# Will this change to a Trainium2 kernel pass its check?

The kernel runs 3 model parts in a row (nemotron, olmoe, olmo) on the 8 cores of one Trainium2 chip. It is written with Tile and Bass and kept as a source tree under src/, which a build step joins into one file. The check builds it, runs it in the instruction-level simulator with the race detector on, and compares the outputs with a reference. The source before the change passes.

## The change

~~~diff
--- a/src/olmoe/loads.py
+++ b/src/olmoe/loads.py
@@ -1,10 +1,10 @@
 from src.common.stream import BESIDE, cut, rows_of
 from src.olmoe.config import HL, KT, XC, XT
 AHEAD = 2
-def qkv_loads(L, names):
+def qkv_loads(L):
     loads = []
-    for n in names:
-        some, L.w[n] = cut(L.sb.w_qkv, n, rows_of(L.ins[n], KT), [KT])
+    for n, sizes in (("w_q", [KT]), ("w_k", [KT // 2, KT // 2]), ("w_v", [KT])):
+        some, L.w[n] = cut(L.sb.w_qkv, n, rows_of(L.ins[n], KT), sizes)
         loads += some
     return loads
 def out_loads(L):
@@ -25,10 +25,13 @@
         loads += some
         L.w["w_down"].append(rows)
     return loads
+def load_first(L, behind):
+    L.w = {}
+    loads = qkv_loads(L)
+    L.stream.load("e_first", loads[:2], behind)
+    L.ahead = loads[2:]
 def load_ahead(L, behind):
-    L.w = {}
-    loads = qkv_loads(L, ("w_q", "w_k", "w_v")) + out_loads(L) + half_loads(L, 0, "w_gate")
-    L.stream.load("e_ahead", loads, behind)
+    L.stream.load("e_ahead", L.ahead + out_loads(L) + half_loads(L, 0, "w_gate"), behind)
 def load_down_ahead(L):
     L.w["w_down"] = []
     L.stream.load("e_down_ahead", down_loads(L, L.sb.w_down_ahead, range(AHEAD)))
--- a/src/schedule.py
+++ b/src/schedule.py
@@ -59,7 +59,7 @@
     room = (*n_down.make_room(n), e.x, *e_attend.make_room(e))
     with n.xchg.block("sum", room, n_down.TRANSFERS + 1, own_sends=True):
         n_down.send_next(n)
-        e_loads.load_ahead(e, n.xchg.sent(n.parts))
+        e_loads.load_first(e, n.xchg.sent(n.parts))
         n_finish.own_centers(n, e.ownsel)
         n_finish.open_next(n)
         n_down.below_next(n)
@@ -67,6 +67,7 @@
         rest = n_down.Rest(n)
         enter("n.finish")
         n_finish.sum_next(n, e.x, e.rowsel)
+        e_loads.load_ahead(e, n.xchg.sent(e.x))
         e_prepare.spread_input_gain(e)
         rest.add_right(range(9))
         rest.add_below(range(9))
~~~

## Review

The diff splits the OLMoE load-ahead into load_first and load_ahead. What does the whole of src/olmoe/loads.py do with cut, L.stream.load and L.w before the change?

~~~text
$ cat -n src/olmoe/loads.py | sed -n '1,70p'
1	from src.common.stream import BESIDE, cut, rows_of
2	from src.olmoe.config import HL, KT, XC, XT
3	AHEAD = 2
4	def qkv_loads(L, names):
5	    loads = []
6	    for n in names:
7	        some, L.w[n] = cut(L.sb.w_qkv, n, rows_of(L.ins[n], KT), [KT])
8	        loads += some
9	    return loads
10	def out_loads(L):
11	    loads, L.w["w_o"] = cut(L.sb.w_o, "wo", L.ins["w_o"].rearrange("(h p) c -> p h c", h=HL), [HL])
12	    return loads
13	def half_loads(L, c, name):
14	    area = {(1, "w_gate"): L.sb.gate_1, (1, "w_up"): L.sb.up_1}.get((c, name), L.sb.half_0)
15	    loads = []
16	    for e in range(XC):
17	        half = L.ins[name][e].rearrange("(c p j) f -> c p j f", c=2, j=8)[c]
18	        some, L.w[name, e, c] = cut(area, f"{name}{e}_{c}", half, [8])
19	        loads += some
20	    return loads
21	def down_loads(L, area, experts):
22	    loads = []
23	    for x in experts:
24	        some, rows = cut(area, f"wd{x}", rows_of(L.ins["w_down"][x], 4), [4] if x < XT - 1 else [2, 2], BESIDE)
25	        loads += some
26	        L.w["w_down"].append(rows)
27	    return loads
28	def load_ahead(L, behind):
29	    L.w = {}
30	    loads = qkv_loads(L, ("w_q", "w_k", "w_v")) + out_loads(L) + half_loads(L, 0, "w_gate")
31	    L.stream.load("e_ahead", loads, behind)
32	def load_down_ahead(L):
33	    L.w["w_down"] = []
34	    L.stream.load("e_down_ahead", down_loads(L, L.sb.w_down_ahead, range(AHEAD)))
35	def load_down(L):
36	    L.stream.load("e_down", down_loads(L, L.sb.w_down, range(AHEAD, XT)))
37	def load_rest(L):
38	    L.stream.load("e_rest", half_loads(L, 0, "w_up"))
~~~

The file shows load_ahead resets L.w, cuts w_q, w_k, w_v, w_o and the first half of w_gate, and issues one L.stream.load named e_ahead with a behind argument. How do cut, rows_of and the stream's load in src/common/stream.py place tiles, group the transfers, and use behind and the name?

~~~text
$ cat -n src/common/stream.py | sed -n '1,80p'
1	from typing import Any, NamedTuple
2	from src.common.base import BF16, KIB
3	from src.common.order import hold, let_go
4	BESIDE = 2 * KIB
5	class Load(NamedTuple):
6	    tile: Any
7	    source: Any
8	    part: Any = None
9	    piece: int | None = None
10	    def start(self, queue):
11	        kw = {} if self.piece is None else {"max_dma_last_dim": self.piece}
12	        return queue.dma_start(out=self.tile[:] if self.part is None else self.part, in_=self.source, **kw)
13	def cut(area, name, source, sizes, piece=None):
14	    loads, slices, at = [], [], 0
15	    for n in sizes:
16	        tile = area.tile([source.shape[0], n, *source.shape[2:]], BF16, f"{name}_{at}")
17	        loads.append(Load(tile, source[:, at : at + n], piece=piece))
18	        slices += [tile[:, i] for i in range(n)]
19	        at += n
20	    return loads, slices
21	def rows_of(weight, k):
22	    return weight.rearrange("(p k) n -> p k n", k=k)
23	class Stream:
24	    LANES = 8
25	    def __init__(self, tc):
26	        self.tc, self.nc = tc, tc.nc
27	        self.lanes = [tc.alloc_semaphore(f"lane{k}") for k in range(self.LANES)]
28	        self.loads, self.last = 0, {}
29	    def load(self, name, loads, after=()):
30	        done, count = {}, {}
31	        with self.tc.tile_critical(name=f"load_{name}", done=done) as section:
32	            for load in loads:
33	                lane = self.lanes[self.loads % self.LANES]
34	                self.loads += 1
35	                if before := count.get(lane, 0):
36	                    self.nc.sync.wait_ge(lane, before)
37	                count[lane] = before + 16
38	                load.start(self.nc.sync).then_inc(lane, 16)
39	                done[lane, count[lane]] = [load.tile]
40	                self.last[lane] = load.tile
41	        for one in after:
42	            hold(self.tc, section, one, "DMA engines reserved for an exchange")
43	    def single(self, load, beside=()):
44	        inst = load.start(self.nc.sync)
45	        for one in beside:
46	            let_go(self.tc, inst, one, "they write other partitions")
47	    def small(self, name, loads):
48	        sem = self.tc.alloc_semaphore(f"small_{name}")
49	        tiles = list({id(load.tile): load.tile for load in loads}.values())
50	        with self.tc.tile_critical(name=f"small_{name}", done={(sem, 16 * len(loads)): tiles}):
51	            for load in loads:
52	                load.start(self.nc.scalar).then_inc(sem, 16)
53	    def landed(self):
54	        return list(self.last.values())
~~~

stream.py lines 13 to 42 show that each size becomes its own tile, that lanes rotate over eight semaphores, that counts restart at 0 in each section, and that behind becomes a hold on the section. What stands around the two new places in src/schedule.py?

~~~text
$ cat -n src/schedule.py | sed -n '1,80p'
1	from src.common.base import BF16
2	from src.common.layer import Layer
3	from src.common.pe import keep_warm
4	from src.nemotron import down as n_down
5	from src.nemotron import finish as n_finish
6	from src.nemotron import loads as n_loads
7	from src.nemotron.attend import attend as n_attend
8	from src.nemotron.config import NEXT_D, NEXT_T
9	from src.nemotron.plan import BANKS as N_BANKS
10	from src.nemotron.project import project as n_project
11	from src.nemotron.start import start as n_start
12	from src.nemotron.up import expand as n_expand
13	from src.olmo import finish as o_finish
14	from src.olmo import loads as o_loads
15	from src.olmo import prepare as o_prepare
16	from src.olmo import qkv as o_qkv
17	from src.olmo.config import B, D
18	from src.olmo.mlp import mlp
19	from src.olmo.plan import BANKS as O_BANKS
20	from src.olmo.project import project as o_project
21	from src.olmo.scores import all_scores, early_keys
22	from src.olmo.values import mix
23	from src.olmoe import attend as e_attend
24	from src.olmoe import finish as e_finish
25	from src.olmoe import loads as e_loads
26	from src.olmoe import prepare as e_prepare
27	from src.olmoe.down import down as e_down
28	from src.olmoe.experts import expand as e_expand
29	from src.olmoe.experts import gather as e_gather
30	from src.olmoe.overflow import overflow
31	from src.olmoe.plan import BANKS as E_BANKS
32	from src.olmoe.rows import TRANSFERS, make_room, rows, share
33	WARM_SUMS, WARM_X2 = 5, 4
34	def run(p):
35	    n = Layer(p, "nemotron", p.outs[0], N_BANKS, warm_cols=128)
36	    e = Layer(p, "olmoe", p.outs[1], E_BANKS)
37	    o = Layer(p, "olmo", p.outs[2], O_BANKS)
38	    nemotron(p.arena.enter, n, e)
39	    olmoe(p.arena.enter, n, e, o)
40	    olmo(p.arena.enter, n, e, o, p)
41	def nemotron(enter, n, e):
42	    enter("n.start")
43	    n_start(n)
44	    enter("n.attend")
45	    n_attend(n)
46	    enter("n.project")
47	    sent = n_project(n)
48	    enter("n.up")
49	    n_loads.load_second(n, [sent])
50	    n.c.fill_rest()
51	    e_prepare.load_small_inputs(e)
52	    e_prepare.make_constants(e)
53	    n_finish.make_selectors(n)
54	    n_expand(n)
55	    enter("n.down")
56	    e_prepare.finish_constants(e)
57	    n_finish.fill_selectors(n)
58	    e.x = e.sb.x.tile([NEXT_T, NEXT_D], BF16, "e_x")
59	    room = (*n_down.make_room(n), e.x, *e_attend.make_room(e))
60	    with n.xchg.block("sum", room, n_down.TRANSFERS + 1, own_sends=True):
61	        n_down.send_next(n)
62	        e_loads.load_ahead(e, n.xchg.sent(n.parts))
63	        n_finish.own_centers(n, e.ownsel)
64	        n_finish.open_next(n)
65	        n_down.below_next(n)
66	        keep_warm(e, WARM_SUMS)
67	        rest = n_down.Rest(n)
68	        enter("n.finish")
69	        n_finish.sum_next(n, e.x, e.rowsel)
70	        e_prepare.spread_input_gain(e)
71	        rest.add_right(range(9))
72	        rest.add_below(range(9))
73	        rest.move_out()
74	        enter("e.attend")
75	        e_attend.start(e)
76	        e_attend.attend(e, rest.send)
77	def olmoe(enter, n, e, o):
78	    n_finish.store_next(n, e.x)
79	    enter("e.rows")
80	    with e.xchg.block("rows", make_room(e), TRANSFERS, own_sends=True):
~~~

Lines 60 to 76 of src/schedule.py, read with the diff, show the "sum" exchange block opening before both loads, with enter("n.finish") now between them and load_ahead held behind n.xchg.sent(e.x). The meaning of sent and block is still unseen. Which lines of src/ name xchg, sent or own_sends, and which file holds the exchange?

~~~text
$ grep -rnE 'def sent|\.sent\(|own_sends|def block|class .*xch|class Exch|xchg' src
src/nemotron/down.py:67:        L.xchg.scatter(flat(L.parts_below), flat(L.part_below), "R (h S a) f -> S (R h a) f", sizes={"h": 2})
src/nemotron/norm2.py:20:        L.xchg.received(one, L.x2_all[n].tile)
src/nemotron/norm2.py:29:        accumulate(L.nc, out, pairs, start=k == 0, each=L.xchg.reader(L.part), skip_group_check=True)
src/nemotron/project.py:16:    with L.xchg.block("x2", (first.tile, last.tile, L.part, L.x2_rows), 5):
src/nemotron/project.py:29:        each = L.xchg.reader(L.mix_all[h].tile)
src/nemotron/project.py:51:    L.xchg.gather(L.part[:], hilo[:], "R p a f -> S (R p) a f")
src/nemotron/project.py:60:        L.xchg.scatter(L.x2_rows[rows], mine[:], "R (S a) f -> S a (R f)")
src/nemotron/gathered.py:14:        L.xchg.gather(self.tile[:].rearrange("p r n t -> p r (n t)"), mine[:].rearrange("p n t -> p (n t)"))
src/nemotron/finish.py:74:    L.xchg.collect(pieces, (L.right, L.below), engines=COLLECT_ENGINES, local=True)
src/nemotron/attend.py:29:    with L.xchg.block("mix", (first.tile, last.tile), 2):
src/schedule.py:60:    with n.xchg.block("sum", room, n_down.TRANSFERS + 1, own_sends=True):
src/schedule.py:62:        e_loads.load_ahead(e, n.xchg.sent(n.parts))
src/schedule.py:80:    with e.xchg.block("rows", make_room(e), TRANSFERS, own_sends=True):
src/schedule.py:86:        e.xchg.settle("rows")
src/schedule.py:94:    with e.xchg.block("hidden", room, e_finish.TRANSFERS + n_finish.TRANSFERS + 1, own_sends=True):
src/schedule.py:113:        e.xchg.settle("hidden")
src/schedule.py:115:    with o.xchg.block("olmo", o_qkv.make_room(o), o_finish.TRANSFERS, own_sends=True):
src/common/token_rows.py:13:    L.xchg.scatter(parts, part, TOKEN_ROWS)
src/common/token_rows.py:15:    L.xchg.gather(out, rows[0:SPREAD:STEP], STACK)
src/common/token_rows.py:20:    return accumulate(L.nc, ps[:], [(selector, column)], start=False, each=L.xchg.reader(parts))
src/common/layer.py:11:        self.stream, self.xchg, self.signals = Stream(tc), Exchange(tc), Signals(tc)
src/common/layer.py:16:        landed = [*self.stream.landed(), *self.xchg.landed, *read]
src/common/layer.py:33:        self.stream, self.xchg, self.signals, self.c = program.stream, program.xchg, program.signals, program.c
src/common/exchange.py:12:class Exchange(PointToPoint):
src/common/exchange.py:21:    def block(self, name, outs, transfers, own_sends=False):
src/common/exchange.py:23:            replica_groups=GROUPS, sems=transfers + own_sends, shared_outs=[whole(t) for t in outs], stream=name
src/common/exchange.py:26:            self.own, self.sources = self.slots.pop() if own_sends else None, []
src/common/exchange.py:27:            if own_sends:
src/common/exchange.py:55:        for send in self.sent(tile):
src/common/exchange.py:60:    def sent(self, tile):
src/common/norms.py:16:    L.xchg.gather(every[:], mine[:], STACK)
src/common/norms.py:20:    L.xchg.received(one, every)
src/common/norms.py:23:    L.xchg.received(one, every)
src/olmoe/experts.py:41:    L.xchg.received(square_sum(nc, L.rstd2[:], L.x2[:], L.sb.junk.tile([T, D], BF16, "sq_junk2")[:]), L.x2)
src/olmoe/experts.py:77:    L.xchg.to_team(L.hid_all, src, TEAM)
src/olmoe/overflow.py:46:        with L.xchg.block("over", [every], 1):
src/olmoe/overflow.py:47:            L.xchg.gather(every[:], hidT[:].rearrange("p k t -> p (k t)"))
src/olmoe/rows.py:16:    L.xchg.settle("sum")
src/olmoe/finish.py:13:    L.xchg.hand_on(x_next, slice(0, NEXT_T), L.y[0:NEXT_T, :].unsqueeze(1))
src/olmoe/finish.py:15:    L.xchg.collect_by_ports(lambda r: L.full[r // TEAM][r % TEAM], L.y, groups, first=NEXT_T)
(49 lines in all)
~~~

The grep places block and sent in src/common/exchange.py at lines 21 and 60. What does Exchange do in block, sent, received and settle, and what would sent(e.x) return?

~~~text
$ cat -n src/common/exchange.py | sed -n '1,80p'
1	from contextlib import contextmanager
2	from src.common.base import GROUPS, N_CORES
3	from src.common.collect import PointToPoint
4	from src.common.order import let_go
5	SLOTS = "R p f -> S p R f"
6	STACK = "R a f -> S (R a) f"
7	SLICES = "R p S f -> S p R f"
8	COLUMNS = "R p (S f) -> S p R f"
9	TOKEN_ROWS = "R (S a) f -> S (R a) f"
10	def whole(tile):
11	    return tile[(slice(None),) * len(tile.shape)]
12	class Exchange(PointToPoint):
13	    def __init__(self, tc):
14	        self.tc, self.nc = tc, tc.nc
15	        self.cc, self.slots = None, []
16	        self.sends = {}
17	        self.landed = []
18	        self.own, self.sources = None, []
19	        self.unsettled = {}
20	    @contextmanager
21	    def block(self, name, outs, transfers, own_sends=False):
22	        with self.tc.collective(
23	            replica_groups=GROUPS, sems=transfers + own_sends, shared_outs=[whole(t) for t in outs], stream=name
24	        ) as self.cc:
25	            self.slots, self.landed = list(self.cc.sems), list(outs)
26	            self.own, self.sources = self.slots.pop() if own_sends else None, []
27	            if own_sends:
28	                self.unsettled[name] = self.cc, self.own, self.sources
29	            yield self
30	        assert not self.slots, f"{name}: {len(self.slots)} semaphores too many"
31	        self.cc = None
32	    def settle(self, name):
33	        cc, own, sources = self.unsettled.pop(name)
34	        total = sum(count for _, count in sources)
35	        cc.wait_inc(own, total, acquire_for_writing=[src for src, _ in sources], block_collective=True)
36	    def slot(self):
37	        return self.slots.pop(0)
38	    def _broadcast(self, pairs, whole, **pattern):
39	        sem, total, how = self.slot(), 0, {"local_sem": self.own} if self.own else {}
40	        for dst, src in pairs:
41	            total += self.cc.remote_dma_broadcast_einops(dst, src, remote_sem=sem, **pattern, **how)
42	            self.sources.append((src, self.nc.gpsimd.remote_dma_broadcast_local_sem_inc))
43	            self.sends.setdefault(dst.tensor.name, []).append(self.cc.last_trigger)
44	        return self.cc.wait_inc(sem, total, acquire=[whole])
45	    def gather(self, dst, src, pattern=SLOTS):
46	        return self._broadcast([(dst, src)], dst, repeat=pattern)
47	    def gather_parts(self, pairs, whole, pattern=STACK):
48	        return self._broadcast(pairs, whole[:], repeat=pattern)
49	    def scatter(self, dst, src, pattern=SLICES, sizes=None):
50	        return self._broadcast([(dst, src)], dst, rearrange=pattern, sizes=sizes)
51	    def hand_on(self, x, rows, src):
52	        columns = x[rows].rearrange("t (g r f) -> t g r f", g=src.shape[1], r=N_CORES)
53	        return self.gather(columns, src, "R p g f -> S p g R f")
54	    def received(self, inst, tile):
55	        for send in self.sent(tile):
56	            let_go(self.tc, inst, send, "the receive semaphore covers the send to oneself")
57	        return inst
58	    def reader(self, tile):
59	        return lambda inst: self.received(inst, tile)
60	    def sent(self, tile):
61	        return self.sends[tile[:].tensor.name]
~~~

exchange.py lines 38 to 44 and 60 to 61 show that sent returns the triggers recorded under the tensor name of the destination, raising an error if none was recorded. Does sum_next in src/nemotron/finish.py record a send into e.x?

~~~text
$ cat -n src/nemotron/finish.py | sed -n '1,80p'
1	from src.common.base import ACT, ALU, BF16, F32, N_CORES
2	from src.common.constants import clear
3	from src.common.pe import accumulate
4	from src.common.routes import COLLECT_ENGINES, store_on_rank0
5	from src.common.token_rows import SPREAD, STEP, TR, add_parts, by_columns, dense, flat, gather_rows, open_sums
6	from src.nemotron.config import D, NEXT_D, NEXT_T, T
7	from src.nemotron.down import below_columns
8	LATE = (T - NEXT_T) // N_CORES
9	TRANSFERS = 1
10	def make_selectors(L):
11	    nc, keep = L.nc, L.sb.keep.tile
12	    rows = TR + LATE
13	    L.sel_next, *L.sel_below = (keep([rows, TR, STEP], BF16, f"sel_{k}") for k in ("next", "below0", "below1"))
14	    L.own_late = keep([T - NEXT_T, TR, STEP], BF16, "own_late")
15	    clear(nc, L.sel_next, *L.sel_below, L.own_late)
16	def fill_selectors(L):
17	    nc, ident = L.nc, L.c.ident
18	    nc.vector.tensor_copy(L.sel_next[:, :, 0], ident[0 : TR + LATE, 0:TR])
19	    for h, sel in enumerate(L.sel_below):
20	        nc.vector.tensor_copy(sel[:, LATE * h : LATE * (h + 1), 0], ident[0 : TR + LATE, TR : TR + LATE])
21	        own = L.own.part(ident, LATE)[0 : T - NEXT_T]
22	        nc.scalar.copy(out=L.own_late[:, LATE * h : LATE * (h + 1), 0:1], in_=own.unsqueeze(2))
23	def own_centers(L, own):
24	    ps = L.ps("c_own", [SPREAD, 3])
25	    late = dense(L.own_late), L.c_tok[0 : T - NEXT_T, 1:2]
26	    for k, pair in enumerate(((flat(own), L.c_tok[:, 0:1]), (dense(own), L.c_tok[:, 0:1]), late)):
27	        out = ps[0 : pair[0].shape[1], k : k + 1]
28	        accumulate(L.nc, out, [pair], start=k == 0, skip_group_check=True)
29	    L.c_own = L.sb.keep.tile([SPREAD, 3], F32, "c_own")
30	    L.nc.vector.tensor_copy(L.c_own[:, 0:1], ps[:, 0:1])
31	    L.nc.vector.tensor_copy(L.c_own[0:TR, 1:3], ps[0:TR, 1:3])
32	def move_out(L, k, out, ps, center):
33	    if k % 2:
34	        return L.nc.scalar.activation(out=out, in_=ps, func=ACT.Identity, bias=center)
35	    return L.nc.vector.tensor_scalar(out=out, in0=ps, scalar1=center, scalar2=None, op0=ALU.add)
36	def open_next(L):
37	    L.next_banks = [L.ps("sum", [SPREAD, 512]) for _ in range(4)]
38	    open_sums(L.nc, L.next_banks, lambda n: [(flat(L.sel_next), by_columns(L.x2_rows)[:, n])])
39	def sum_next(L, x_next, rowsel):
40	    rows = L.sb.x_rows.tile([SPREAD, NEXT_D], BF16, "x_rows")
41	    for n, ps in enumerate(L.next_banks):
42	        add_parts(L, ps, flat(rowsel), L.parts, by_columns(L.parts)[:, n])
43	        move_out(L, n, by_columns(rows)[:, n], ps[:], L.c_own[:, 0:1])
44	    gather_rows(L, x_next[:], rows)
45	def make_late_room(L):
46	    L.right = L.nc.dram_tensor("n_right", [NEXT_T, D - NEXT_D], BF16)
47	    L.below = L.nc.dram_tensor("n_below", [T - NEXT_T, D], BF16)
48	    return L.right, L.below
49	def sum_rest(L, rowsel):
50	    nc, x2 = L.nc, by_columns(L.x2_rows)
51	    right = L.sb.late_rows.tile([TR, 1024], BF16, "right_rows")
52	    below = L.sb.late_rows.tile([TR, 3, 512], BF16, "below_rows")
53	    at = lambda h, q: below_columns(h, q) // 512
54	    for q in range(2):
55	        ps = L.ps("late_sum", [TR, 512])
56	        open_sums(nc, [ps], lambda _: [(dense(L.sel_next), x2[:, at(q, 2)])])
57	        add_parts(L, ps, dense(rowsel), L.parts_right, by_columns(L.parts_right)[:, q])
58	        move_out(L, q, by_columns(right)[:, q], ps[:], L.c_own[0:TR, 1:2])
59	    for q in range(3):
60	        ps = L.ps("late_sum", [TR, 512])
61	        open_sums(nc, [ps], lambda _: [(dense(L.sel_below[h]), x2[:, at(h, q)]) for h in range(2)])
62	        add_parts(L, ps, dense(rowsel), L.parts_below, L.parts_below[:, q])
63	        move_out(L, q, below[:, q], ps[:], L.c_own[0:TR, 2:3])
64	    L.rest = right, below
65	def send_rest(L):
66	    right, below = L.rest
67	    pieces = [(lambda r: L.right[TR * r : TR * (r + 1), :], right[:])]
68	    for h in range(2):
69	        rows, first = slice(LATE * h, LATE * (h + 1)), lambda r: L.below[LATE * r : LATE * (r + 1), :]
70	        place = lambda r, h=h: first(r)[:, 1024 * h : 1024 * (h + 1)]
71	        pieces.append((place, below[rows, 0:2].rearrange("p q c -> p (q c)")))
72	        place = lambda r, h=h: first(r)[:, NEXT_D + 512 * h : NEXT_D + 512 * (h + 1)]
73	        pieces.append((place, below[rows, 2]))
74	    L.xchg.collect(pieces, (L.right, L.below), engines=COLLECT_ENGINES, local=True)
75	def store_next(L, x_next):
76	    store_on_rank0(L.tc, [(L.out[0:NEXT_T, 0:NEXT_D], x_next[:])])
77	def store_rest(L):
78	    moves = [(L.out[0:NEXT_T, NEXT_D:D], L.right[:, :]), (L.out[NEXT_T:T, :], L.below[:, :])]
79	    store_on_rank0(L.tc, moves)
~~~

finish.py line 44 sends rows to x_next through gather_rows, and token_rows.py line 15 gathers into out, so sent(e.x) is likely non-empty at the new line after sum_next. Hazards to decide: placement in w_qkv and in areas entered late, sync-queue order behind the e.x send, and readers of two w_k tiles. Where does src/ name w_qkv, w_k, half_0, the w_o area, or the arena?

~~~text
$ grep -rnE 'w_qkv|w_k|half_0|sb\.w_o|"w_o"|w_o\b|class Arena|def enter|n\.finish|e\.ahead|L\.w\[|\.w\[' src
src/nemotron/down.py:14:    w, at = (L.w["w_down", 0], column) if column < NEXT_D else (L.w["w_down", 1], column - NEXT_D)
src/nemotron/config.py:22:    return {"w_q": cols, "w_k": cols, "w_v": cols, "w_o": cols, "w_up": cols, "w_down": (EVERY, None)}
src/nemotron/project.py:28:        pairs = ((w[:, n * 128 : (n + 1) * 128], L.mix_all[h](r)) for r, w in enumerate(L.w["w_o"][h]))
src/nemotron/plan.py:5:    "w_qkv": Span(SIDE, 30 * KIB, "n.start", "n.attend"),
src/nemotron/plan.py:6:    "w_o": Span(R3, 18 * KIB, "n.start", "n.project"),
src/nemotron/plan.py:15:    "hid": Span(R3 + 4096, 5120, "n.up", "n.finish"),
src/nemotron/plan.py:16:    "part": Span(MID + 54 * KIB, 9216, "n.down", "n.finish"),
src/nemotron/plan.py:17:    "recv": Span(R3, 4096, "n.down", "n.finish"),
src/nemotron/plan.py:20:    "x_rows": Span(MID + 8 * KIB, 4096, "n.finish", "n.finish"),
src/nemotron/up.py:26:            ps[:, c0 + lo : c0 + hi], lhsT=L.w["w_up"][n, r][:, f * 128 : (f + 1) * 128], rhs=L.h2[:, n, r, lo:hi],
src/nemotron/loads.py:26:    for name, n in (("w_k", XC), ("w_q", 4), ("w_v", XC)):
src/nemotron/loads.py:28:            some, slices = cut(L.sb.w_qkv, f"{name}{b}", by_partition(L.ins[name])[:, b], [n] * (XC // n))
src/nemotron/loads.py:33:    wo = L.ins["w_o"].rearrange("(r h p) f -> h p r f", r=N_CORES, h=HEADS)
src/nemotron/loads.py:34:    loads, L.w["w_o"] = zip(*(cut(L.sb.w_o, f"wo{h}", wo[h], [N_CORES]) for h in range(HEADS)))
src/nemotron/loads.py:43:    L.w["w_up"] |= {(n, r): one for r, one in zip(range(lo, hi), slices)}
src/nemotron/loads.py:48:    loads, L.w["w_down", g] = cut(L.sb.w_down, f"wd{g}", wd[:, :, columns], tiles)
src/nemotron/qkv.py:14:        project(L, L.kk, L.w["w_k"][j], j, start=j == 0)
src/nemotron/qkv.py:19:        project(L, L.zv, L.w["w_v"][j], j, part=part, start=j == 0)
src/nemotron/qkv.py:22:    w = lambda h, j: L.w["w_q"][j][:, h * 128 : (h + 1) * 128]
src/schedule.py:68:        enter("n.finish")
src/common/stages.py:7:    "n.finish",
src/common/arena.py:60:class Arena:
src/common/arena.py:68:    def enter(self, stage):
src/olmoe/down.py:32:        add_to(L, ps_y, by_token[:, i], L.w["w_down"][XT - 1][i])
src/olmoe/down.py:57:        rhs=L.w["w_down"][XC * r + x][i], start=(i == 0), stop=(i == 3),
src/olmoe/experts.py:57:                lhsT=L.hT[2 * c + j // 4][:, j % 4, s], rhs=L.w[name, e, c][j][:, cols],
src/olmoe/config.py:22:        "w_k": (None, EVERY),
src/olmoe/config.py:24:        "w_o": (EVERY, None),
src/olmoe/rows.py:33:        accumulate(L.nc, ps, ((L.mixT[:, h], L.w["w_o"][h][:, cols]) for h in range(HL)))
src/olmoe/plan.py:4:    "w_qkv": Span(SIDE, 24 * KIB, "n.down", "e.attend"),
src/olmoe/plan.py:5:    "w_o": Span(SIDE + 24 * KIB, 8 * KIB, "n.down", "e.rows"),
src/olmoe/plan.py:6:    "half_0": Span(LOW, 64 * KIB, "n.down", "e.gather"),
src/olmoe/loads.py:7:        some, L.w[n] = cut(L.sb.w_qkv, n, rows_of(L.ins[n], KT), [KT])
src/olmoe/loads.py:11:    loads, L.w["w_o"] = cut(L.sb.w_o, "wo", L.ins["w_o"].rearrange("(h p) c -> p h c", h=HL), [HL])
src/olmoe/loads.py:14:    area = {(1, "w_gate"): L.sb.gate_1, (1, "w_up"): L.sb.up_1}.get((c, name), L.sb.half_0)
src/olmoe/loads.py:18:        some, L.w[name, e, c] = cut(area, f"{name}{e}_{c}", half, [8])
src/olmoe/loads.py:26:        L.w["w_down"].append(rows)
src/olmoe/loads.py:30:    loads = qkv_loads(L, ("w_q", "w_k", "w_v")) + out_loads(L) + half_loads(L, 0, "w_gate")
src/olmoe/loads.py:33:    L.w["w_down"] = []
src/olmoe/attend.py:22:    for i, name in enumerate(("w_q", "w_k")):
(62 lines in all)
~~~

src/olmoe/plan.py lines 4 to 6 give w_qkv 24 KiB at SIDE, w_o 8 KiB behind it, half_0 64 KiB at LOW, each from n.down, and attend.py line 22 names w_q and w_k. How does olmoe/attend.py read the w slices?

~~~text
$ cat -n src/olmoe/attend.py | sed -n '1,80p'
1	from src.common.base import ACT, ALU, BF16, F32, N_CORES, bcast_lead
2	from src.common.norms import inverse_rms, inverse_sqrt, share_sums, square_sum, times, totals_along, totals_down
3	from src.common.pe import (
4	    accumulate, by_dve, in_banks, keep_warm, row_to_all, spread_rows, times_gain, transposed,
5	)
6	from src.common.softmax import exp_rows, normalize_rows
7	from src.olmoe.config import D, DC, HD, HL, KT, NEG, SCORE_SCALE, T
8	from src.olmoe.loads import load_rest
9	WARM_X = 4
10	def make_room(L):
11	    L.st_every = L.sb.make.tile([N_CORES, 2 * T], F32, "st_every")
12	    return (L.st_every,)
13	def start(L):
14	    load_rest(L)
15	    rotation_tables(L)
16	    keep_warm(L, WARM_X)
17	    transpose_x(L)
18	    input_rms(L)
19	def attend(L, behind_sums):
20	    L.ps_qk, L.ps_v = [L.ps(name, [T, DC]) for name in "qk"], L.ps("v", [T, DC])
21	    L.st = L.sb.work.tile([T, 2], F32, "st")
22	    for i, name in enumerate(("w_q", "w_k")):
23	        project(L, L.ps_qk[i][:], name)
24	        row_sum(L, i)
25	    send_row_sums(L)
26	    behind_sums()
27	    rotate(L)
28	    project(L, L.ps_v[:], "w_v")
29	    value_rows(L)
30	    raw_scores(L)
31	    keep_warm(L, 15)
32	    norm_factors(L)
33	    keep_warm(L, 10)
34	    mix(L)
35	def transpose_x(L):
36	    L.xT = L.sb.x_work.tile([128, KT, T], BF16, "xT")
37	    columns = transposed(L, [L.x[:, k::KT] for k in range(KT)])
38	    in_banks(L, "xT", L.xT[:], 4, columns, BF16, times_gain(L, L.ga, 4))
39	def input_rms(L):
40	    L.rstd = L.sb.const.tile([T, 1], F32, "e_rstd")
41	    inverse_rms(L.nc, L.rstd[:], L.x[:], L.sb.x_work.tile([T, D], BF16, "sq_junk")[:], L.eps)
42	def project(L, out, name):
43	    accumulate(L.nc, out, zip((L.xT[:, i] for i in range(KT)), L.w[name]))
44	def rotation_tables(L):
45	    nc, work = L.nc, L.sb.work
46	    ps_g = L.ps("g", [T, 2 * DC])
47	    row_to_all(nc, ps_g[:], L.gqk_row[:].rearrange("o i c -> o (i c)"), L.c.ones[0:1])
48	    ps_r = L.ps("r", [T, 2, HD // 2])
49	    for i, name in enumerate(("cos", "sin")):
50	        spread_rows(nc, ps_r[:, i], L.rows[name][:].rearrange("a (j f) -> a j f", j=8), L.spread)
51	    cs = work.tile([T, 2, HD // 2], F32, "cs")
52	    nc.vector.tensor_copy(out=cs[:], in_=ps_r[:])
53	    shape = [T, 4 * HL, HD // 2]
54	    L.gc, L.gs = (work.tile(shape, F32, name) for name in ("gc", "gs"))
55	    g = ps_g[:].rearrange("p (n e) -> p n e", n=4 * HL)
56	    for out, i in ((L.gc, 0), (L.gs, 1)):
57	        nc.vector.tensor_tensor(out=out[:], in0=g, in1=bcast_lead(cs[:, i], 4 * HL), op=ALU.mult)
58	def row_sum(L, i):
59	    junk = L.sb.work.tile([T, DC], F32, f"st_junk{i}")
60	    square_sum(L.nc, L.st[:, i : i + 1], L.ps_qk[i][:], junk[:], scale=L.rstd[:])
61	def send_row_sums(L):
62	    ps = L.ps("st", [1, 2, T])
63	    for i in range(2):
64	        L.nc.tensor.matmul(ps[:, i], lhsT=L.st[:, i : i + 1], rhs=L.c.ident_f[:], start=True, stop=True)
65	    share_sums(L, L.st_every, ps[:].rearrange("o i t -> o (i t)"), L.sb.make, L.nc.scalar.copy)
66	def rotate(L):
67	    nc, work = L.nc, L.sb.work
68	    a, b = (work.tile([T, 2 * HL, 2, HD // 2], F32, f"rot_{n}") for n in "ab")
69	    for i, ps in enumerate(L.ps_qk):
70	        for out, t in ((a, L.gc), (b, L.gs)):
71	            nc.vector.scalar_tensor_tensor(
72	                out=out[:, HL * i : HL * (i + 1)].rearrange("p h w e -> p (h w e)"), in0=ps[:], scalar=L.rstd[:],
73	                in1=t[:, 2 * HL * i : 2 * HL * (i + 1)].rearrange("p n e -> p (n e)"), op0=ALU.mult, op1=ALU.mult,
74	            )
75	    L.qk = work.tile([T, 2 * HL, 2, HD // 2], BF16, "qk")
76	    nc.vector.tensor_tensor(out=L.qk[:, :, 0], in0=a[:, :, 0], in1=b[:, :, 1], op=ALU.subtract)
77	    nc.vector.tensor_tensor(out=L.qk[:, :, 1], in0=a[:, :, 1], in1=b[:, :, 0], op=ALU.add)
78	def value_rows(L):
79	    L.v = L.sb.work.tile([T, HL, HD], BF16, "e_v")
80	    L.nc.scalar.activation(
~~~

attend.py lines 42 to 43 zip the xT columns with the slices of L.w[name], so two w_k tiles still give KT slices. How does src/common/arena.py place an area's tiles?

~~~text
$ cat -n src/common/arena.py | sed -n '1,80p'
1	from collections import Counter
2	from contextlib import contextmanager
3	from itertools import combinations
4	from types import SimpleNamespace
5	from typing import NamedTuple
6	from src.common.base import BF16, F32, KIB, bytes_of
7	from src.common.stages import STAGES
8	SBUF_BYTES = 212832
9	BANK_BYTES = 2 * KIB
10	LOW = 0
11	MID = 64 * KIB
12	SIDE = 128 * KIB
13	R0 = 160 * KIB
14	R1 = R0 + 2560
15	R2 = R1 + 4096
16	R3 = R2 + 12288
17	R4 = R3 + 9216
18	R5 = R4 + 9216
19	R6 = R5 + 5632
20	class Span(NamedTuple):
21	    at: int
22	    size: int
23	    first: str
24	    last: str
25	    def holds(self, stage):
26	        return STAGES.index(self.first) <= STAGES.index(stage) <= STAGES.index(self.last)
27	    def meets(self, other):
28	        bytes_meet = self.at < other.at + other.size and other.at < self.at + self.size
29	        return bytes_meet and (self.holds(other.first) or other.holds(self.first))
30	class Area:
31	    def __init__(self, arena, name, span):
32	        self.arena, self.name, self.span, self.next = arena, name, span, 0
33	    def tile(self, shape, dtype, name, at=None):
34	        start = self.next if at is None else at
35	        end = start + bytes_of(shape, dtype)
36	        self.next = max(self.next, end)
37	        assert end <= self.span.size, f"{self.name}: {name} ends {end - self.span.size} bytes too late"
38	        assert self.span.holds(self.arena.now), f"{self.name} is not there in {self.arena.now}"
39	        return self.arena.sbuf.tile(shape, dtype, name=name, offset=self.span.at + start)
40	    def slots(self, n, shape, dtype, name):
41	        for turn in range(1 << 30):
42	            yield self.tile(shape, dtype, name, at=turn % n * bytes_of(shape, dtype))
43	class Banks:
44	    def __init__(self, arena, plan):
45	        self.arena, self.plan, self.turns = arena, plan, Counter()
46	        for name in plan:
47	            assert isinstance(plan[name], int) or self._ring(name), f"{name} has no banks"
48	    def _ring(self, name):
49	        while isinstance(self.plan[name], str):
50	            name = self.plan[name]
51	        return name
52	    def __call__(self, name, shape=None, dtype=F32):
53	        ring = self._ring(name)
54	        bank = self.plan[ring]
55	        if not isinstance(bank, int):
56	            bank = bank[self.turns[ring] % len(bank)]
57	            self.turns[ring] += 1
58	        shape = shape or [128, BANK_BYTES // (2 if dtype == BF16 else 4)]
59	        return self.arena.psum.tile(shape, dtype, name=f"ps_{name}", offset=BANK_BYTES * bank)
60	class Arena:
61	    def __init__(self, sbuf, psum, plans):
62	        self.sbuf, self.psum, self.plans, self.now = sbuf, psum, plans, STAGES[0]
63	        spans = {f"{layer}.{name}": span for layer, plan in plans.items() for name, span in plan.items()}
64	        for name, span in spans.items():
65	            assert span.at % 32 == 0 and span.at + span.size <= SBUF_BYTES, f"{name} is outside SBUF"
66	        for (a, one), (b, other) in combinations(spans.items(), 2):
67	            assert not one.meets(other), f"{a} and {b} share bytes in one stage"
68	    def enter(self, stage):
69	        assert STAGES.index(stage) >= STAGES.index(self.now), f"{stage} comes before {self.now}"
70	        self.now = stage
71	    def areas(self, layer):
72	        return SimpleNamespace(**{k: Area(self, f"{layer}.{k}", span) for k, span in self.plans[layer].items()})
73	@contextmanager
74	def open_arena(tc, plans):
75	    with tc.tile_pool(name="sbuf", bufs=1) as sbuf, tc.psum_pool(name="psum", bufs=1) as psum:
76	        yield Arena(sbuf, psum, plans)
~~~

arena.py lines 33 to 39 place tiles one after another inside the area, and lines 66 to 67 refuse areas that share bytes in one stage, so the split w_k keeps the same bytes. Does src/common/token_rows.py really send into x_next and into parts by the same broadcast, so that both triggers are alike?

~~~text
$ cat -n src/common/token_rows.py | sed -n '1,60p'
1	from src.common.exchange import STACK, TOKEN_ROWS
2	from src.common.pe import accumulate
3	TR = 16
4	STEP = 7
5	SPREAD = TR * STEP
6	def by_columns(tile):
7	    return tile[:].rearrange("p (n c) -> p n c", c=512)
8	def flat(selector):
9	    return selector[:].rearrange("p a i -> p (a i)")
10	def dense(selector):
11	    return selector[:, :, 0]
12	def scatter_rows(L, parts, part):
13	    L.xchg.scatter(parts, part, TOKEN_ROWS)
14	def gather_rows(L, out, rows):
15	    L.xchg.gather(out, rows[0:SPREAD:STEP], STACK)
16	def open_sums(nc, banks, pairs):
17	    for n, ps in enumerate(banks):
18	        accumulate(nc, ps[:], pairs(n), stop=False)
19	def add_parts(L, ps, selector, parts, column):
20	    return accumulate(L.nc, ps[:], [(selector, column)], start=False, each=L.xchg.reader(parts))
~~~

Lines 14 to 15 of token_rows.py send x_next by gather and line 13 sends parts by scatter; both use _broadcast, so sent(e.x) holds a trigger of the same kind. The size of each load still depends on constants. Which values do KT and XC have in src/olmoe/config.py, so that KT // 2 and the 24 KiB of w_qkv can be checked?

~~~text
$ cat -n src/olmoe/config.py | sed -n '1,40p'
1	from src.common.base import EVERY, N_CORES
2	T = 128
3	D = 2048
4	DC = D // N_CORES
5	HL = 2
6	HD = 128
7	X = 32
8	XC = X // N_CORES
9	TEAM = 4
10	XT = XC * TEAM
11	DT = D // TEAM
12	F = 512
13	CAP = 32
14	KT = D // 128
15	EPS = 1e-05
16	SCORE_SCALE = 0.088388348
17	NEG = -1.0e30
18	NEXT_T = 48
19	def input_shard_spec():
20	    return {
21	        "w_q": (None, EVERY),
22	        "w_k": (None, EVERY),
23	        "w_v": (None, EVERY),
24	        "w_o": (EVERY, None),
25	        "g_qn": (EVERY,),
26	        "g_kn": (EVERY,),
27	        "w_gate": (EVERY, None, None),
28	        "w_up": (EVERY, None, None),
29	        "w_down": ("core_a", None, ("core_b", "hbm")),
30	    }
~~~

config.py gives KT 16, DC 256 and XC 4. Does src/common/stages.py put n.finish between n.down and e.attend, as the area assertions require?

~~~text
$ cat -n src/common/stages.py | sed -n '1,32p'
1	STAGES = (
2	    "n.start",
3	    "n.attend",
4	    "n.project",
5	    "n.up",
6	    "n.down",
7	    "n.finish",
8	    "e.attend",
9	    "e.rows",
10	    "e.share",
11	    "e.late",
12	    "e.overflow",
13	    "e.gather",
14	    "e.expand",
15	    "e.down",
16	    "e.finish",
17	    "o.start",
18	    "o.attend",
19	    "o.values",
20	    "o.project",
21	    "o.mlp",
22	    "o.finish",
23	)
~~~

In stages.py, n.finish stands at line 7 between n.down and e.attend, so the spans of plan.py lines 4 to 6 hold at the later place. Placement and readers are closed by printed lines; the body of hold in src/common/order.py is not printed. Does the check accept the changed kernel?

## Verdict

1. The change splits e_ahead: e_first loads w_q and half of w_k behind the parts send; the other seven loads follow sum_next, held on the e.x send. w_k becomes two tiles.
2. Memory: arena.py 33-39 places tiles consecutively. With KT 16 and DC 256, w_q, w_k and w_v still fill 24 KiB. Spans in olmoe/plan.py 4-6 cover n.finish (stages.py 6-8).
3. Readers: attend.py 42-43 zips 16 xT columns with 16 w_k slices in the same order.
4. Lanes: stream.py uses eight, with counts that restart at 0 in each section. The old section had eight loads; the new ones have two and seven.
5. Hold: token_rows.py 15 and exchange.py 43 record the trigger before sent(e.x) is called. finish.py 39-44 issues no sync transfer there, so a cycle is unlikely.

Forecast: passes.

## The check

~~~text
tile_stack_nemotron_olmoe_olmo_b.py: 51 modules, 2797 lines
Relative error of output 0 in the simulator: 6.171e-03
Relative error of output 1 in the simulator: 7.142e-03
Relative error of output 2 in the simulator: 8.822e-03
1 passed
~~~

## What the pass rests on

The changed kernel passed with errors of 6.171e-03, 7.142e-03 and 8.822e-03. The tiles of w_k and w_v now exist from load_first on, while the writes of the second w_k tile and of w_v are traced in load_ahead. What do the docs say of a read traced before the first write of its tile: refused at build, or found by the simulator?

~~~text
$ grep -rnE 'uninitialized|unwritten|never written|before (it is|its|any|the first) writ|program order|trace order|potentially conflicting' docs/trainium-docs/programming-models/02-tile.md
(nothing)
~~~

That page has no line with those words. Which library files hold the checks that a read finds bytes last written through its own tensor, or that a tile was written before it is read?

~~~text
$ grep -rnE 'potentially conflicting|uninitialized|read before (it|any|being)|never written|without (a|any) (prior |earlier )?writ' lib/concourse
(library or docs, not printed)
~~~

The grep pointed to lib/concourse/bass_interp_rust.pyi lines 453 and 1131, which declare a parameter check_uninitialized_reads with default True; no printed line shows a refusal at the build. With load_ahead traced after e_attend.attend, does the check report a read of a w_k or w_v tile before its own load?

load_first already allocates both w_k tiles and w_v and enters their slices in L.w, so project finds them without any load. When load_ahead is traced after attend, no transfer into w_k_8 is traced ahead of its readers, and the matmuls of the second w_k half at SIDE + 12 KiB should read bytes that nemotron's tenants of SIDE left there: a bad read in the simulator.

~~~diff
--- a/src/schedule.py
+++ b/src/schedule.py
@@ -67,7 +67,6 @@
         rest = n_down.Rest(n)
         enter("n.finish")
         n_finish.sum_next(n, e.x, e.rowsel)
-        e_loads.load_ahead(e, n.xchg.sent(e.x))
         e_prepare.spread_input_gain(e)
         rest.add_right(range(9))
         rest.add_below(range(9))
@@ -75,6 +74,7 @@
         enter("e.attend")
         e_attend.start(e)
         e_attend.attend(e, rest.send)
+        e_loads.load_ahead(e, n.xchg.sent(e.x))
 def olmoe(enter, n, e, o):
     n_finish.store_next(n, e.x)
     enter("e.rows")
~~~

Bad read: the build likely succeeds, and the simulator stops at a PE matmul that reads the second w_k tile, w_k_8, with a message of uninitialized or potentially conflicting bytes.

~~~text
tile_stack_nemotron_olmoe_olmo_b.py: 51 modules, 2797 lines
E   concourse.bass_interp.WorkerFailure: Worker process crashed during simulation: 1 (exit code 1), 2 (exit code 1), 3 (exit code 1), 4 (exit code 1), 6 (exit code 1), 7 (exit code 1), 8 (exit code 1)
E   Worker 1 raised RuntimeError: Attempt to read data for sbuf tensor w_k_8_1687 (id: 178) accessed memory that's potentially conflicting with
E     - rows2_1486 (debug: Some(OpDebugInfo(OpDebugInfoData { op_name: None, tensorizer_id: None, filename: Some("tile_stack_nemotron_olmoe_olmo_b.py"), lineno: Some(87), bass_funcname: Some("common_arena__Area.tile"), kernel_name: Some("test_tile_stack_nemotron_olmoe_olmo_b:timed_kernel"), 
E    [len(self.mem_ids) = 405]
E   caused by RuntimeError: in instruction I-1924: OpDebugInfo(OpDebugInfoData { op_name: None, tensorizer_id: None, filename: Some("tile_stack_nemotron_olmoe_olmo_b.py"), lineno: Some(675), bass_funcname: Some("common_pe__accumulate"), kernel_name: Some("test_tile_stack_nemotron_olmoe_olmo_b:timed_kernel"), 
E   (The other workers' errors are in this exception's `raised`, and on stderr.)
1 failed
~~~

## Why

load_first in src/olmoe/loads.py creates both w_k tiles and w_v and enters their slices in L.w, but starts only the transfers of w_q and the first w_k half. Those of w_k_8 and w_v start in load_ahead, which the changed src/schedule.py traces before e_attend.attend, whose project reads the slices. That version passed. With load_ahead traced after attend, worker 1 failed in accumulate, where a read of w_k_8 met bytes potentially conflicting with rows2; this bears out that order for w_k_8. The runs do not isolate w_v, the hold on the e.x send or the changed lanes. In these runs, the kernel held with the loads of w_q, w_k and w_v all traced before attend, and failed with those of w_k_8 and w_v traced after it.

Read before the verdict: src/olmoe/loads.py:1-70, src/common/stream.py:1-80, src/schedule.py:1-80, src/common/exchange.py:1-80, src/nemotron/finish.py:1-80, src/olmoe/attend.py:1-80, src/common/arena.py:1-80, src/common/token_rows.py:1-60, src/olmoe/config.py:1-40, src/common/stages.py:1-32.
